# Will this change to a Trainium2 kernel pass its check?

The kernel runs 3 model parts in a row (pe, gru, lumina) on the 8 cores of one Trainium2 chip. It is written with Tile and Bass and kept as a source tree under src/, which a build step joins into one file. The check builds it, runs it in the instruction-level simulator with the race detector on, and compares the outputs with a reference. The source before the change passes.

## The change

~~~diff
--- a/src/common/rope.py
+++ b/src/common/rope.py
@@ -1,5 +1,12 @@
 from concourse import mybir
 ALU = mybir.AluOpType
+def load(stream, queue, source, csrow, j, blocks):
+    tickets, tile = [], 0
+    for at, w in blocks:
+        src = source[at : at + 128 * w, :].rearrange("(p n) d -> p n d", n=w)
+        tickets.append(stream.load(queue, csrow[:, j, tile : tile + w, :], src))
+        tile += w
+    return tickets
 def duplicate(nc, csrow, out, n):
     made = []
     for j in range(2):
@@ -7,4 +14,6 @@
             dst = out[:, j, :, 64 * h : 64 * h + 64].rearrange("p n (i two) -> p n i two", two=2)
             made.append(nc.scalar.copy(dst, csrow[:, j, :, :].unsqueeze(3).broadcast_to([128, n, 32, 2])))
     return made
+def transpose(nc, dup, j, tile, w, n, ident, ps):
+    return nc.tensor.matmul(ps[:, n :: w] if w > 1 else ps, lhsT=dup[:, j, tile, :], rhs=ident, start=True, stop=True, skip_group_check=True)
 
--- a/src/lumina/qkv.py
+++ b/src/lumina/qkv.py
@@ -7,11 +7,9 @@
     rope.duplicate(nc, t["lcs"], t["lcsdup"], 2)
     for j, out in enumerate(("cosL", "sinL")):
         for n in range(2):
-            ps = a.bank_bf(2 + j, 128, at=128 * n)
-            nc.tensor.transpose(ps, t["lcsdup"][:, j, n, :], k.ident)
-        for n in range(2):
-            dst = t[out][:, :].rearrange("p (s m i) -> p s m i", s=8, m=2)[:, :, :, n::2]
-            nc.vector.tensor_copy(dst, a.bank_bf(2 + j, 128, at=128 * n).rearrange("p (m s u) -> p s m u", m=2, s=8))
+            rope.transpose(nc, t["lcsdup"], j, n, 2, n, k.ident, a.bank(2 + j, 256))
+        dst = t[out][:, :].rearrange("p (s m i) -> p s m i", s=8, m=2)
+        nc.vector.tensor_copy(dst, a.bank(2 + j, 256).rearrange("p (m s i) -> p s m i", m=2, s=8))
 def project(nc, a, t, k):
     nc.gpsimd.tensor_copy(t["hn2"][:, :, :].rearrange("p q (s i) -> p s q i", s=8), t["hn_all"][:, :, :, :])
     w, h = t["lwqkv"], t["hn2"]
--- a/src/pe/load.py
+++ b/src/pe/load.py
@@ -1,4 +1,5 @@
 from concourse import bass
+from src.common import rope
 from src.pe import config as c
 VECS = (("pe_b_q", 0, 1), ("pe_b_k", 1, 1), ("pe_g_m", 2, 8), ("pe_b_m", 10, 8), ("pe_b_up", 18, 32))
 BC = ("pe_ls_a", "pe_b_o", "pe_ls_m", "pe_b_down")
@@ -9,7 +10,7 @@
     for i in range(c.TILES):
         k["x", i] = stream.load(sp, t["x"][:, i, :], x[:, i, :])
     k["gb"] = [stream.load(act, t["gb_a"][:, j, :], ins[name].rearrange("(p j) -> p j", j=8)) for j, name in enumerate(("pe_g_a", "pe_b_a"))]
-    k["cs"] = [stream.load(act, t["csrow"][:, j, :, :], ins[name].rearrange("(p n) d -> p n d", n=c.TILES)) for j, name in enumerate(("pe_cos", "pe_sin"))]
+    k["cs"] = [x for j, name in enumerate(("pe_cos", "pe_sin")) for x in rope.load(stream, act, ins[name], t["csrow"], j, ((0, 4), (512, 4), (1024, 2)))]
     k["w"] = [stream.load(act, t["wraw"][:, m, :, :], ins[name].rearrange("(p j) n -> p j n", j=8)) for m, name in enumerate(("pe_w_q", "pe_w_k", "pe_w_v"))]
     k["bv"] = stream.load(act, t["bvraw"][:, :], ins["pe_b_v"][:].partition_broadcast(1))
     k["vec"] = [stream.load(act, t["vrow"][row : row + n, :], ins[name].rearrange("(c p) -> c p", p=128)) for name, row, n in VECS]
--- a/src/pe/proj.py
+++ b/src/pe/proj.py
@@ -5,6 +5,7 @@
 def bc(t, own, j):
     return t["bc_" + own][0 : OWN[own], j, :]
 def fold_scale(nc, t, s, stream, tk):
+    s.ro.wait(nc.gpsimd, 6)
     stream.need(nc.gpsimd, tk["bc"][0])
     for ch in range(c.K):
         stream.need(nc.gpsimd, tk["w_o"][ch // 4])
--- a/src/pe/qkv.py
+++ b/src/pe/qkv.py
@@ -11,22 +11,27 @@
         stream.need(nc.scalar, ticket)
     for made in rope.duplicate(nc, t["csrow"], t["csdup"], c.TILES):
         s.cd.up(made)
+BLOCKS = ((0, 4, 2, 6, 0), (512, 4, 3, 7, 0), (1024, 2, 4, 5, 0))
 def table_transposes(nc, a, t, k, s):
     s.cd.wait(nc.tensor, 4)
     s.be.wait(nc.tensor, 2)
     for j in range(2):
-        for n in range(c.TILES):
-            ps = a.bank_bf(4 + 2 * j + n // 8, 128, at=128 * (n % 8))
-            last = nc.tensor.transpose(ps, t["csdup"][:, j, n, :], k.ident)
+        tile = 0
+        for at, w, *banks in BLOCKS:
+            for n in range(w):
+                last = rope.transpose(nc, t["csdup"], j, tile, w, n, k.ident, a.bank(banks[j], 128 * w))
+                tile += 1
         s.ct.up(last)
 def table_copies(nc, a, t, s):
     for j, out in enumerate(("cosT", "sinT")):
         s.ct.wait(nc.scalar, j + 1)
-        s.cs.up(nc.scalar.copy(t[out][:, :].rearrange("d (p n) -> d n p", n=c.TILES), a.bank_bf(4 + 2 * j, 1280).rearrange("d (n p) -> d n p", n=c.TILES)))
+        nc.scalar.copy(t[out][:, 0:1024], a.bank(BLOCKS[0][2 + j], 1024))
+        s.cs.up(nc.scalar.copy(t[out][:, 1024:1280], a.bank(BLOCKS[2][2 + j], 256)))
 def project(nc, a, t, s, m):
     col, at, n, _ = unit(m)
     s.ws.wait(nc.tensor, 8)
     s.ht.wait(nc.tensor, (at + n) // 128)
+    s.cs.wait(nc.tensor, 2)
     s.qb.wait(nc.tensor, m - 1)
     ps = a.bank(2 + m % 2, n)
     for ch in range(c.K):
--- a/src/schedule.py
+++ b/src/schedule.py
@@ -30,6 +30,7 @@
     k.early(nc)
     stream = Stream(tc)
     tk = front.section(tc, a, t, k, ins, stream)
+    tc.no_sync_barrier()
     load.own_rows(nc, t, ins, pid)
     k.late(nc)
     exchange.scatter(tc, [(t["recv_g"][:, :, :], t["send_g"][:, :, :]), (t["recv_e"][:, :, :], t["send_e"][:, :, :])])
~~~

## Review

The diff moves the table transposes in src/pe/qkv.py to plain matmuls into fp32 banks and adds waits on cs and ro. This look opens the whole of src/pe/qkv.py: which engine waits and increments each of these semaphores, and which banks do the units of project use?

~~~text
$ cat -n src/pe/qkv.py | sed -n '1,75p'
1	from concourse import mybir
2	from src.common import rope
3	from src.pe import config as c
4	AF = mybir.ActivationFunctionType
5	ALU = mybir.AluOpType
6	def unit(m):
7	    at, n = c.GROUPS[m // 2]
8	    return (0 if m % 2 else 1), at, n, ("QT" if m % 2 else "KT")
9	def duplicate(nc, t, s, stream, tk):
10	    for ticket in tk["cs"]:
11	        stream.need(nc.scalar, ticket)
12	    for made in rope.duplicate(nc, t["csrow"], t["csdup"], c.TILES):
13	        s.cd.up(made)
14	def table_transposes(nc, a, t, k, s):
15	    s.cd.wait(nc.tensor, 4)
16	    s.be.wait(nc.tensor, 2)
17	    for j in range(2):
18	        for n in range(c.TILES):
19	            ps = a.bank_bf(4 + 2 * j + n // 8, 128, at=128 * (n % 8))
20	            last = nc.tensor.transpose(ps, t["csdup"][:, j, n, :], k.ident)
21	        s.ct.up(last)
22	def table_copies(nc, a, t, s):
23	    for j, out in enumerate(("cosT", "sinT")):
24	        s.ct.wait(nc.scalar, j + 1)
25	        s.cs.up(nc.scalar.copy(t[out][:, :].rearrange("d (p n) -> d n p", n=c.TILES), a.bank_bf(4 + 2 * j, 1280).rearrange("d (n p) -> d n p", n=c.TILES)))
26	def project(nc, a, t, s, m):
27	    col, at, n, _ = unit(m)
28	    s.ws.wait(nc.tensor, 8)
29	    s.ht.wait(nc.tensor, (at + n) // 128)
30	    s.qb.wait(nc.tensor, m - 1)
31	    ps = a.bank(2 + m % 2, n)
32	    for ch in range(c.K):
33	        last = nc.tensor.matmul(ps, lhsT=t["wqkv"][:, col, ch, :], rhs=t["hT"][:, ch, at : at + n], start=ch == 0, stop=ch == c.K - 1)
34	    s.pj.up(last)
35	def add_bias(nc, a, t, s, m):
36	    col, at, n, _ = unit(m)
37	    s.be.wait(nc.scalar, 2)
38	    s.pj.wait(nc.scalar, m + 1)
39	    s.qb.up(nc.scalar.activation(t["qk0"][:, col, at : at + n], a.bank(2 + m % 2, n), AF.Identity, bias=t["beff"][:, col : col + 1]))
40	def rotate(nc, a, t, k, s, m):
41	    col, at, n, _ = unit(m)
42	    s.qb.wait(nc.tensor, m + 1)
43	    s.cs.wait(nc.tensor, 2)
44	    s.t1.wait(nc.tensor, m - 1)
45	    s.rt.up(nc.tensor.matmul(a.bank(4 + m % 2, n), lhsT=k.rot, rhs=t["qk0"][:, col, at : at + n], start=True, stop=True))
46	def combine(nc, a, t, s, m):
47	    col, at, n, out = unit(m)
48	    cols = slice(at, at + n)
49	    tmp, dst = t["rope_tmp"][:, m % 2, 0:n], t[out][:, cols]
50	    s.cs.wait(nc.vector, 2)
51	    s.qb.wait(nc.vector, m + 1)
52	    nc.vector.tensor_tensor(out=dst, in0=t["qk0"][:, col, cols], in1=t["cosT"][:, cols], op=ALU.mult)
53	    s.rt.wait(nc.vector, m + 1)
54	    s.t1.up(nc.vector.tensor_tensor(out=tmp, in0=a.bank(4 + m % 2, n), in1=t["sinT"][:, cols], op=ALU.mult))
55	    s.t1.wait(nc.vector, m + 1)
56	    s.ro.up(nc.vector.tensor_tensor(out=dst, in0=dst, in1=tmp, op=ALU.add))
57	def values(nc, a, t, s, v):
58	    s.ws.wait(nc.tensor, 8)
59	    s.ht.wait(nc.tensor, 2 * v + 2)
60	    s.cs.wait(nc.tensor, 2)
61	    s.vv.wait(nc.tensor, v - 1)
62	    for i in range(2):
63	        ps = a.bank(6 + v % 2, 128, at=128 * i)
64	        for ch in range(c.K):
65	            nc.tensor.matmul(ps, lhsT=t["hT"][:, ch, 128 * (2 * v + i) : 128 * (2 * v + i) + 128], rhs=t["wqkv"][:, 2, ch, :], start=ch == 0, stop=False)
66	        last = nc.tensor.matmul(ps, lhsT=t["ones"][0:1, :], rhs=t["bvrow"][:, :], start=False, stop=True)
67	    s.pv.up(last)
68	def store_values(nc, a, t, s, v):
69	    s.pv.wait(nc.scalar, v + 1)
70	    out = t["V"][:, 2 * v : 2 * v + 2, :].rearrange("p n (x d) -> p n x d", x=3)[:, :, 0::2, :]
71	    s.vv.up(nc.scalar.copy(out, a.bank(6 + v % 2, 256).rearrange("p (n x d) -> p n x d", n=2, x=2)))
~~~

Project uses banks 2 and 3, rotate 4 and 5, values 6 and 7; by BLOCKS in the diff the tables now occupy every bank from 2 to 7. This look, from a.bank in src/pe/qkv.py, lists which places in src/ take a PSUM bank and how a.bank is defined: who else lies in banks 2 to 7?

~~~text
$ grep -rnE 'bank\(|bank_bf\(|def bank|psum|PSUM' src
src/pe/proj.py:25:                last = nc.tensor.matmul(a.bank(n, rows=slice(0, 96)), lhsT=t["recv_g"][:, ch, :], rhs=t["w_o"][:, ch, 512 * n : 512 * n + 512], start=ch == 0, stop=ch == 7)
src/pe/proj.py:30:                last = nc.tensor.matmul(a.bank(2, rows=slice(64 * n, 64 * n + 64)), lhsT=t["recv_e"][:, ch, :], rhs=t["w_o"][:, ch, 512 * n : 512 * n + 512], start=ch == 0, stop=ch == 7)
src/pe/proj.py:37:    s.xa.up(nc.vector.tensor_tensor(out=xb, in0=a.bank(n if own == "g" else 2, rows=rows), in1=xb, op=ALU.add))
src/pe/mlp.py:19:    ps = a.bank(UP_BANKS[m % 4], 160)
src/pe/mlp.py:25:    s.ge.up(nc.scalar.activation(t["hid"][:, m, :], a.bank(UP_BANKS[m % 4], 160), AF.Gelu_apprx_tanh, bias=t["vec"][:, 18 + m : 19 + m]))
src/pe/mlp.py:32:        last = nc.tensor.matmul(a.bank(2 + n, rows=slice(0, 96)), lhsT=t["hid"][:, m, 0:96], rhs=t["w_down"][:, m, 512 * n : 512 * n + 512], start=i == 0, stop=i == M - 1)
src/pe/mlp.py:37:        last = nc.tensor.matmul(a.bank(6, rows=slice(64 * n, 64 * n + 64)), lhsT=t["hid"][:, m, 96:160], rhs=t["w_down"][:, m, 512 * n : 512 * n + 512], start=i == 0, stop=i == M - 1)
src/pe/mlp.py:45:    s.fy.up(nc.vector.tensor_tensor(out=tmp, in0=a.bank(2 + n if own == "g" else 6, rows=rows), in1=bc(t, own, 2)[:, cols], op=ALU.mult))
src/pe/ln_m.py:25:    s.fm.up(norm.fold_mix(nc, a.bank(3, 2), k.mix2, mv(t, "e")))
src/pe/ln_m.py:28:    s.fo.up(nc.vector.tensor_copy(mv(t, "e"), a.bank(3, 2)))
src/pe/ln_m.py:45:            ps = a.bank_bf(4 + ch // 5, 96, at=128 * (ch % 5))
src/pe/ln_m.py:53:            last = nc.tensor.transpose(a.bank_bf(3 - j // 2, 128, at=128 * (j % 2)), h[:, 128 * j : 128 * j + 128], k.ident)
src/pe/ln_m.py:67:            scale(nc, t, s, eng, ch, t["h2T"][:, ch, 0:96], a.bank_bf(4 + ch // 5, 96, at=128 * (ch % 5)))
src/pe/ln_m.py:72:                scale(nc, t, s, eng, 4 * f + j, t["h2T"][:, 4 * f + j, 96:160], a.bank_bf(3 - j // 2, 64, at=128 * (j % 2) + 64 * f))
src/pe/ln_a.py:13:    s.vt.up(nc.tensor.transpose(a.bank_bf(7, 64)[:, 0:50], t["vrow"][:, :], k.ident[0:50, 0:50]))
src/pe/ln_a.py:16:    s.vec.up(nc.vector.tensor_copy(t["vec"][:, 0:50], a.bank_bf(7, 64)[:, 0:50]))
src/pe/ln_a.py:24:            pe.matmul(a.bank(6, 1, at=m), lhsT=t["wraw"][:, m, ch, :], rhs=b_a[:, ch : ch + 1], start=ch == 0, stop=ch == c.K - 1)
src/pe/ln_a.py:25:    row = a.bank(6, 128, rows=slice(0, 1), at=64)
src/pe/ln_a.py:32:    s.be.up(nc.vector.tensor_tensor(out=t["beff"][:, 0:2], in0=a.bank(6, 2), in1=t["vec"][:, 0:2], op=ALU.add))
src/pe/ln_a.py:33:    s.be.up(nc.vector.tensor_copy(t["bvrow"][:, :], a.bank(6, 128, rows=slice(0, 1), at=64)))
src/pe/ln_a.py:62:    ps, h = a.bank_bf(i % 2), t["hrow"][:, i % 2, :]
src/pe/ln_a.py:68:    ps = a.bank_bf(i % 2).rearrange("p (c r) -> p c r", c=c.K)
src/pe/attention.py:25:        last = nc.tensor.matmul(a.bank((u + h) % 3, w), lhsT=t["QT"][head(h), q], rhs=t["KT"][head(h), at : at + w], start=True, stop=True)
src/pe/attention.py:31:        s.mx.up(attend.maxima(nc, a.bank((use(p) + h) % 3, CHUNKS[p % 3][1]), t["mx"][:, i % 2, h, p % 3 : p % 3 + 1]))
src/pe/attention.py:40:    ps = a.bank_bf(u % 3, 256, rows=slice(0, 65))
src/pe/attention.py:47:    s.mx.up(nc.vector.tensor_copy(t["nmT"][0:65, BLOCKS[b] : BLOCKS[b] + Q], a.bank_bf(u % 3, 256, rows=slice(0, 65))))
src/pe/attention.py:60:            nc.tensor.matmul(a.bank(pair + h, Q, at=Q * kt), lhsT=t["KT"][head(h), keys], rhs=t["QT"][head(h), q], start=kt == 0, stop=False, skip_group_check=True)
src/pe/attention.py:64:        last = nc.tensor.matmul(a.bank(pair + h).rearrange("p (n q) -> p n q", n=2), lhsT=t["ones"][r, :], rhs=both, start=False, stop=True, skip_group_check=True)
src/pe/attention.py:69:    s.ex.up(nc.scalar.activation(t["PT"][:, n % 3, :], a.bank(4 + 2 * (n % 2), 1024), AF.Exp, scale=c.SCALE))
src/pe/attention.py:78:            last = nc.tensor.matmul(a.bank(3, Q, at=Q * h), lhsT=t["V"][:, j, 64 * h : 64 * h + 128], rhs=t["PT"][:, n % 3, 512 * h + Q * kt : 512 * h + Q * kt + Q],
src/pe/attention.py:86:        s.ln.up(attend.log_sums(nc, a.bank(3, Q, rows=head(1 - h), at=Q * h), rc[head(h)]))
src/pe/attention.py:93:        ps, rc = a.bank(3, Q, rows=head(h), at=Q * h), t["rc"][head(h), b % 2, :]
src/pe/qkv.py:19:            ps = a.bank_bf(4 + 2 * j + n // 8, 128, at=128 * (n % 8))
src/pe/qkv.py:25:        s.cs.up(nc.scalar.copy(t[out][:, :].rearrange("d (p n) -> d n p", n=c.TILES), a.bank_bf(4 + 2 * j, 1280).rearrange("d (n p) -> d n p", n=c.TILES)))
src/pe/qkv.py:31:    ps = a.bank(2 + m % 2, n)
src/pe/qkv.py:39:    s.qb.up(nc.scalar.activation(t["qk0"][:, col, at : at + n], a.bank(2 + m % 2, n), AF.Identity, bias=t["beff"][:, col : col + 1]))
src/pe/qkv.py:45:    s.rt.up(nc.tensor.matmul(a.bank(4 + m % 2, n), lhsT=k.rot, rhs=t["qk0"][:, col, at : at + n], start=True, stop=True))
src/pe/qkv.py:54:    s.t1.up(nc.vector.tensor_tensor(out=tmp, in0=a.bank(4 + m % 2, n), in1=t["sinT"][:, cols], op=ALU.mult))
src/pe/qkv.py:63:        ps = a.bank(6 + v % 2, 128, at=128 * i)
src/pe/qkv.py:71:    s.vv.up(nc.scalar.copy(out, a.bank(6 + v % 2, 256).rearrange("p (n x d) -> p n x d", n=2, x=2)))
(87 lines in all)
~~~

The listing was cut at 40 of 87 lines, so the bank definition and the lumina users are unseen; it pointed to src/pe/ln_a.py lines 13 to 33 for banks 6 and 7. Hazards so far: tables over ln_a results in 6 and 7, project over tables in 2 and 3. Who waits on and counts be, vt and vec there?

~~~text
$ cat -n src/pe/ln_a.py | sed -n '1,72p'
1	from concourse import mybir
2	from src.common import norm
3	from src.pe import config as c
4	AF = mybir.ActivationFunctionType
5	ALU = mybir.AluOpType
6	def gain(nc, t, s, stream, tk):
7	    for ticket in tk["gb"]:
8	        stream.need(nc.vector, ticket)
9	    s.vec.up(nc.vector.tensor_copy(t["vec"][:, 50:58], t["gb_a"][:, 0, :]))
10	def vectors(nc, a, t, k, s, stream, tk):
11	    for ticket in tk["vec"]:
12	        stream.need(nc.tensor, ticket)
13	    s.vt.up(nc.tensor.transpose(a.bank_bf(7, 64)[:, 0:50], t["vrow"][:, :], k.ident[0:50, 0:50]))
14	def store_vectors(nc, a, t, s):
15	    s.vt.wait(nc.vector, 1)
16	    s.vec.up(nc.vector.tensor_copy(t["vec"][:, 0:50], a.bank_bf(7, 64)[:, 0:50]))
17	def biases(nc, a, t, s, stream, tk):
18	    pe = nc.tensor
19	    for ticket in tk["gb"] + tk["w"] + [tk["bv"]]:
20	        stream.need(pe, ticket)
21	    b_a = t["gb_a"][:, 1, :]
22	    for m in range(2):
23	        for ch in range(c.K):
24	            pe.matmul(a.bank(6, 1, at=m), lhsT=t["wraw"][:, m, ch, :], rhs=b_a[:, ch : ch + 1], start=ch == 0, stop=ch == c.K - 1)
25	    row = a.bank(6, 128, rows=slice(0, 1), at=64)
26	    for ch in range(c.K):
27	        pe.matmul(row, lhsT=b_a[:, ch : ch + 1], rhs=t["wraw"][:, 2, ch, :], start=ch == 0, stop=False)
28	    s.bm.up(pe.matmul(row, lhsT=t["ones"][0:1, 0:1], rhs=t["bvraw"][:, :], start=False, stop=True))
29	def store_biases(nc, a, t, s):
30	    s.bm.wait(nc.vector, 1)
31	    s.vec.wait(nc.vector, 2)
32	    s.be.up(nc.vector.tensor_tensor(out=t["beff"][:, 0:2], in0=a.bank(6, 2), in1=t["vec"][:, 0:2], op=ALU.add))
33	    s.be.up(nc.vector.tensor_copy(t["bvrow"][:, :], a.bank(6, 128, rows=slice(0, 1), at=64)))
34	def scale_weights(nc, t, s, stream, tk, eng, chunks):
35	    s.vec.wait(eng, 1)
36	    for ticket in tk["w"]:
37	        stream.need(eng, ticket)
38	    for ch in chunks:
39	        out, w, g = t["wqkv"][:, :, ch, :], t["wraw"][:, :, ch, :], t["vec"][:, 50 + ch : 51 + ch]
40	        if eng is nc.scalar:
41	            s.ws.up(eng.activation(out, w, AF.Copy, scale=g))
42	        else:
43	            s.ws.up(eng.tensor_scalar(out, w, g, None, ALU.mult))
44	def stats(nc, t, s, stream, tk, i):
45	    stream.need(nc.vector, tk["x", i])
46	    raw = t["raw"][:, i % 2, :]
47	    for j in range(2):
48	        s.st.up(nc.vector.bn_stats(out=raw[:, 6 * j : 6 * j + 6], in_=t["x"][:, i, 512 * j : 512 * j + 512]))
49	def aggregate(nc, t, s, i):
50	    s.st.wait(nc.vector, 2 * i + 2)
51	    s.ag.up(nc.vector.bn_aggr(out=t["mv"][:, i, :], in_=t["raw"][:, i % 2, :]))
52	def rstd(nc, t, k, s, i):
53	    s.ag.wait(nc.gpsimd, i + 1)
54	    s.rs.up(norm.rstd(nc, t["mv"][:, i, 1:2], t["rs"][:, i : i + 1], k.mhalf[:, 0:1], c.EPS, s.ve))
55	def normalize(nc, t, s, i):
56	    s.rs.wait(nc.vector, i + 1)
57	    s.tr.wait(nc.vector, i - 1)
58	    s.hr.up(norm.normalize(nc, t["hrow"][:, i % 2, :], t["x"][:, i, :], t["mv"][:, i, 0:1], t["rs"][:, i : i + 1]))
59	def transpose(nc, a, t, k, s, i):
60	    s.hr.wait(nc.tensor, i + 1)
61	    s.ht.wait(nc.tensor, i - 1)
62	    ps, h = a.bank_bf(i % 2), t["hrow"][:, i % 2, :]
63	    for ch in range(c.K):
64	        last = nc.tensor.transpose(ps[:, 128 * ch : 128 * ch + 128], h[:, ch :: c.K], k.ident)
65	    s.tr.up(last)
66	def evacuate(nc, a, t, s, i):
67	    s.tr.wait(nc.scalar, i + 1)
68	    ps = a.bank_bf(i % 2).rearrange("p (c r) -> p c r", c=c.K)
69	    s.ht.up(nc.scalar.copy(t["hT"][:, :, 128 * i : 128 * i + 128], ps))
~~~

These lines do not show the order in which the pe stages are called. This look, from table_transposes, table_copies and fold_scale in the diff, asks where each is called.

~~~text
$ grep -rnE 'table_transposes|table_copies|fold_scale|qkv\.|front\.section|own_rows|csrow|csdup|ro\.|cosT|def bank|no_sync_barrier' src
src/pe/proj.py:7:def fold_scale(nc, t, s, stream, tk):
src/pe/front.py:34:                qkv.table_transposes(nc, a, t, k, s)
src/pe/front.py:36:                qkv.values(nc, a, t, s, i)
src/pe/front.py:38:                qkv.project(nc, a, t, s, UNIT[op](i))
src/pe/front.py:40:                qkv.rotate(nc, a, t, k, s, UNIT[op.upper()](i))
src/pe/front.py:43:                qkv.duplicate(nc, t, s, stream, tk)
src/pe/front.py:49:                qkv.table_copies(nc, a, t, s)
src/pe/front.py:51:                qkv.store_values(nc, a, t, s, i)
src/pe/front.py:53:                qkv.add_bias(nc, a, t, s, UNIT[op](i))
src/pe/front.py:70:                qkv.combine(nc, a, t, s, UNIT[op.upper()](i))
src/pe/front.py:73:        s.ro.wait(nc.sync, 6)
src/pe/front.py:76:        proj.fold_scale(nc, t, s, stream, tk)
src/pe/plan.py:9:    "csrow": ("A", 62464, (128, 2, 10, 32), BF),
src/pe/plan.py:13:    "csdup": ("D", 19456, (128, 2, 10, 128), BF),
src/pe/plan.py:22:    "cosT": ("D", 4096, (128, 1280), BF),
src/pe/attention.py:20:        s.ro.wait(nc.tensor, 6)
src/pe/load.py:12:    k["cs"] = [stream.load(act, t["csrow"][:, j, :, :], ins[name].rearrange("(p n) d -> p n d", n=c.TILES)) for j, name in enumerate(("pe_cos", "pe_sin"))]
src/pe/load.py:17:def own_rows(nc, t, ins, pid):
src/pe/qkv.py:12:    for made in rope.duplicate(nc, t["csrow"], t["csdup"], c.TILES):
src/pe/qkv.py:14:def table_transposes(nc, a, t, k, s):
src/pe/qkv.py:20:            last = nc.tensor.transpose(ps, t["csdup"][:, j, n, :], k.ident)
src/pe/qkv.py:22:def table_copies(nc, a, t, s):
src/pe/qkv.py:23:    for j, out in enumerate(("cosT", "sinT")):
src/pe/qkv.py:52:    nc.vector.tensor_tensor(out=dst, in0=t["qk0"][:, col, cols], in1=t["cosT"][:, cols], op=ALU.mult)
src/pe/qkv.py:56:    s.ro.up(nc.vector.tensor_tensor(out=dst, in0=dst, in1=tmp, op=ALU.add))
src/schedule.py:32:    tk = front.section(tc, a, t, k, ins, stream)
src/schedule.py:33:    load.own_rows(nc, t, ins, pid)
src/schedule.py:67:    l_qkv.tables(nc, a, t, k)
src/schedule.py:70:    l_qkv.project(nc, a, t, k)
src/schedule.py:71:    l_qkv.norm_and_turn(nc, a, t, k)
src/common/arena.py:34:    def bank(self, i, cols=BANK, rows=slice(0, 128), at=0):
src/common/arena.py:39:    def bank_bf(self, i, cols=2 * BANK, rows=slice(0, 128), at=0):
src/common/rope.py:3:def duplicate(nc, csrow, out, n):
src/common/rope.py:8:            made.append(nc.scalar.copy(dst, csrow[:, j, :, :].unsqueeze(3).broadcast_to([128, n, 32, 2])))
src/lumina/plan.py:26:    "lcsdup": ("B", 57344, (128, 2, 2, 128), BF),
src/lumina/qkv.py:7:    rope.duplicate(nc, t["lcs"], t["lcsdup"], 2)
src/lumina/qkv.py:11:            nc.tensor.transpose(ps, t["lcsdup"][:, j, n, :], k.ident)
~~~

ln_a.py lines 29 to 33 put the two be increments on the vector engine behind the reads of bank 6, and the wait of 2 on be in table_transposes covers those. The grep placed the calls in src/pe/front.py lines 34 to 76. In what order do tensor, scalar and gpsimd run these stages, and does any wait close a circle?

~~~text
$ cat -n src/pe/front.py | sed -n '1,80p'
1	from src.common.sems import sems
2	from src.common.warm import warm
3	from src.lumina import load as l_load
4	from src.pe import attention, ln_a, load, proj, qkv
5	from src.pe import config as c
6	PE = "H X T0 B T1 T2 T3 C K0 T4 Q0 T5 k0 V0 T6 q0 V1 T7 K1 T8 Q1 T9 k1 V2 q1 V3 K2 Q2 k2 V4 q2"
7	ACT = "D W T0 T1 T2 T3 C K0 T4 Q0 T5 V0 T6 V1 T7 K1 T8 Q1 T9 V2 V3 K2 Q2 V4"
8	DVE = "A S0 G0 S1 N0 X G1 W S2 N1 B G2 S3 N2 G3 S4 N3 G4 S5 N4 G5 S6 N5 G6 k0 S7 N6 G7 q0 S8 N7 G8 S9 N8 G9 N9 k1 q1 k2 q2"
9	UNIT = {"K": lambda g: 2 * g, "Q": lambda g: 2 * g + 1}
10	def steps(order):
11	    for step in order.split():
12	        yield step[0], int(step[1:] or 0)
13	def section(tc, a, t, k, ins, stream):
14	    nc = tc.nc
15	    s = sems(tc, "pf", "vt vec bm be ws st ag ve rs hr tr ht cd ct cs pj qb rt t1 ro pv vv s mx nm nt st2 ex po ln rc nd pp wo fin")
16	    done = {}
17	    a.used.clear()
18	    with tc.tile_critical(name="pe_front", done=done):
19	        tk = load.first(nc, t, ins, stream)
20	        nc.scalar.preload_act_table_set("natural_log_exp_and_others")
21	        tk |= load.second(nc, t, ins, stream)
22	        for i in range(c.TILES):
23	            ln_a.rstd(nc, t, k, s, i)
24	        for op, i in steps(PE):
25	            if op == "T":
26	                ln_a.transpose(nc, a, t, k, s, i)
27	            elif op == "H":
28	                warm(nc, a, t, 12)
29	            elif op == "X":
30	                ln_a.vectors(nc, a, t, k, s, stream, tk)
31	            elif op == "B":
32	                ln_a.biases(nc, a, t, s, stream, tk)
33	            elif op == "C":
34	                qkv.table_transposes(nc, a, t, k, s)
35	            elif op == "V":
36	                qkv.values(nc, a, t, s, i)
37	            elif op in "KQ":
38	                qkv.project(nc, a, t, s, UNIT[op](i))
39	            else:
40	                qkv.rotate(nc, a, t, k, s, UNIT[op.upper()](i))
41	        for op, i in steps(ACT):
42	            if op == "D":
43	                qkv.duplicate(nc, t, s, stream, tk)
44	            elif op == "W":
45	                ln_a.scale_weights(nc, t, s, stream, tk, nc.scalar, range(4))
46	            elif op == "T":
47	                ln_a.evacuate(nc, a, t, s, i)
48	            elif op == "C":
49	                qkv.table_copies(nc, a, t, s)
50	            elif op == "V":
51	                qkv.store_values(nc, a, t, s, i)
52	            else:
53	                qkv.add_bias(nc, a, t, s, UNIT[op](i))
54	        for op, i in steps(DVE):
55	            if op == "S":
56	                ln_a.stats(nc, t, s, stream, tk, i)
57	            elif op == "G":
58	                ln_a.aggregate(nc, t, s, i)
59	            elif op == "N":
60	                ln_a.normalize(nc, t, s, i)
61	            elif op == "W":
62	                ln_a.scale_weights(nc, t, s, stream, tk, nc.vector, range(4, 8))
63	            elif op == "A":
64	                ln_a.gain(nc, t, s, stream, tk)
65	            elif op == "X":
66	                ln_a.store_vectors(nc, a, t, s)
67	            elif op == "B":
68	                ln_a.store_biases(nc, a, t, s)
69	            else:
70	                qkv.combine(nc, a, t, s, UNIT[op.upper()](i))
71	        attention.programs(nc, a, t, k, s)
72	        s.vv.wait(nc.sync, 5)
73	        s.ro.wait(nc.sync, 6)
74	        tk["w_down"] = load.down(nc, t, ins, stream, 1)
75	        tk |= l_load.modulation(nc, t, ins, stream)
76	        proj.fold_scale(nc, t, s, stream, tk)
77	        for eng in (nc.vector, nc.scalar, nc.tensor, nc.gpsimd):
78	            s.fin.up(eng.drain(fusable=True))
79	        done[(s.fin.sem, 4)] = a.touched()
80	    return tk
~~~

front.py lines 6 to 7 put C ahead of K0 on both tensor and scalar, so the new cs wait in project follows the evacuations T0 to T3 and closes no circle. Open: the loads grow from two to six tickets. From stream.load in the diff, what do load and need count, and on which semaphore?

~~~text
$ grep -rnE . src/common
src/common/norm.py:1:from concourse import mybir
src/common/norm.py:2:ALU = mybir.AluOpType
src/common/norm.py:3:def fold_in(nc, mv):
src/common/norm.py:4:    return nc.vector.scalar_tensor_tensor(mv[:, 1:2], mv[:, 0:1], mv[:, 0:1], mv[:, 1:2], ALU.mult, ALU.add)
src/common/norm.py:5:def fold_mix(nc, ps, mix, mv):
src/common/norm.py:6:    return nc.tensor.matmul(ps, lhsT=mix, rhs=mv, start=True, stop=True)
src/common/norm.py:7:def fold_out(nc, mv):
src/common/norm.py:8:    return nc.vector.scalar_tensor_tensor(mv[:, 1:2], mv[:, 0:1], mv[:, 0:1], mv[:, 1:2], ALU.mult, ALU.subtract)
src/common/norm.py:9:def rstd(nc, var, out, mhalf, eps, sem, sign=1.0):
src/common/norm.py:10:    if sign == 1.0:
src/common/norm.py:11:        first = nc.gpsimd.tensor_scalar(out, var, eps, None, ALU.add)
src/common/norm.py:12:    else:
src/common/norm.py:13:        first = nc.gpsimd.tensor_scalar(out, var, sign, eps, ALU.mult, ALU.add)
src/common/norm.py:14:    sem.wait(nc.gpsimd, sem.up(first))
src/common/norm.py:15:    return nc.gpsimd.tensor_tensor(out=out, in0=out, in1=mhalf, op=ALU.pow)
src/common/norm.py:16:def normalize(nc, out, x, mean, r):
src/common/norm.py:17:    return nc.vector.tensor_scalar(out, x, mean, r, ALU.subtract, ALU.mult)
src/common/warm.py:1:def warm(nc, a, t, n, bank=7, times=4):
src/common/warm.py:2:    ones = t["ones"][:, :].unsqueeze(1).broadcast_to([128, times, 128])
src/common/warm.py:3:    for _ in range(n):
src/common/warm.py:4:        last = nc.tensor.matmul(a.bank(bank, 128 * times).rearrange("p (n c) -> p n c", n=times), lhsT=t["ones"][:, :], rhs=ones, start=True, stop=True)
src/common/warm.py:5:    return last
src/common/arena.py:1:from concourse import mybir
src/common/arena.py:2:BF = mybir.dt.bfloat16
src/common/arena.py:3:F32 = mybir.dt.float32
src/common/arena.py:4:SIZE = {BF: 2, F32: 4}
src/common/arena.py:5:REGIONS = {"A": (0, 65536), "B": (65536, 65536), "C": (131072, 16384), "D": (147456, 65344)}
src/common/arena.py:6:TOTAL = 212800
src/common/arena.py:7:BANK = 512
src/common/arena.py:8:class Tensors(dict):
src/common/arena.py:9:    def __init__(self, used):
src/common/arena.py:10:        super().__init__()
src/common/arena.py:11:        self.used = used
src/common/arena.py:12:    def __getitem__(self, name):
src/common/arena.py:13:        self.used.add(name)
src/common/arena.py:14:        return super().__getitem__(name)
src/common/arena.py:15:class Arena:
src/common/arena.py:16:    def __init__(self, nc):
src/common/arena.py:17:        self.nc = nc
src/common/arena.py:18:        base = -(-nc.sbuf_base // 32) * 32
(198 lines in all)
~~~

That listing stopped at src/common/arena.py line 18 and did not show load or need; it did show warm writing bank 7 by default from the tensor engine, and front.py line 6 puts that step, H, ahead of X. This look opens src/common/stream.py, from stream.load: which semaphore does each ticket use, and can different loads meet one count?

~~~text
$ cat -n src/common/stream.py | sed -n '1,60p'
1	DEPTH = 12
2	class Stream:
3	    def __init__(self, tc):
4	        self.tc = tc
5	        self.rings = {}
6	        self.seen = {}
7	    def load(self, queue, out, in_):
8	        key = str(queue.engine)
9	        if key not in self.rings:
10	            self.rings[key] = [0, [self.tc.alloc_semaphore(f"load_{key.split('.')[-1]}_{i}") for i in range(DEPTH)]]
11	        ring = self.rings[key]
12	        turn, sem = ring[0] // DEPTH, ring[1][ring[0] % DEPTH]
13	        if turn:
14	            queue.wait_ge(sem, 16 * turn)
15	        queue.dma_start(out=out, in_=in_).then_inc(sem, 16)
16	        ring[0] += 1
17	        return sem, 16 * (turn + 1)
18	    def need(self, engine, ticket):
19	        sem, value = ticket
20	        key = (str(engine.engine), sem.num)
21	        if value > self.seen.get(key, 0):
22	            engine.wait_ge(sem, value)
23	            self.seen[key] = value
~~~

stream.py lines 7 to 17 give each ring twelve semaphores and a wait before reuse, so a ticket stays exact, but four extra act loads move each later load of the act ring four places on. This look opens src/pe/load.py, named by the diff: how many act loads precede and follow the tables?

~~~text
$ cat -n src/pe/load.py | sed -n '1,40p'
1	from concourse import bass
2	from src.pe import config as c
3	VECS = (("pe_b_q", 0, 1), ("pe_b_k", 1, 1), ("pe_g_m", 2, 8), ("pe_b_m", 10, 8), ("pe_b_up", 18, 32))
4	BC = ("pe_ls_a", "pe_b_o", "pe_ls_m", "pe_b_down")
5	def first(nc, t, ins, stream):
6	    k = {}
7	    act, sp = nc.scalar, nc.sync
8	    x = ins["pe_x"].rearrange("(n p) d -> p n d", p=128)
9	    for i in range(c.TILES):
10	        k["x", i] = stream.load(sp, t["x"][:, i, :], x[:, i, :])
11	    k["gb"] = [stream.load(act, t["gb_a"][:, j, :], ins[name].rearrange("(p j) -> p j", j=8)) for j, name in enumerate(("pe_g_a", "pe_b_a"))]
12	    k["cs"] = [stream.load(act, t["csrow"][:, j, :, :], ins[name].rearrange("(p n) d -> p n d", n=c.TILES)) for j, name in enumerate(("pe_cos", "pe_sin"))]
13	    k["w"] = [stream.load(act, t["wraw"][:, m, :, :], ins[name].rearrange("(p j) n -> p j n", j=8)) for m, name in enumerate(("pe_w_q", "pe_w_k", "pe_w_v"))]
14	    k["bv"] = stream.load(act, t["bvraw"][:, :], ins["pe_b_v"][:].partition_broadcast(1))
15	    k["vec"] = [stream.load(act, t["vrow"][row : row + n, :], ins[name].rearrange("(c p) -> c p", p=128)) for name, row, n in VECS]
16	    return k
17	def own_rows(nc, t, ins, pid):
18	    g = ins["pe_x"][c.FIRST :, :].rearrange("(t s) d -> t s d", t=c.STEPS)
19	    for s in range(c.STEPS):
20	        nc.sync.dma_start(out=t["xo_g"][16 * s : 16 * s + 16, :], in_=g[s, bass.ds(pid * 16, 16), :])
21	    for n in range(2):
22	        nc.sync.dma_start(out=t["xo_e"][64 * n : 64 * n + 64, :], in_=ins["pe_x"][bass.ds(pid * 64, 64), 512 * n : 512 * n + 512])
23	def second(nc, t, ins, stream):
24	    k = {}
25	    k["bc"] = [stream.load(nc.sync, t["bc_g"][:, j, :], ins[name][:].partition_broadcast(128)) for j, name in enumerate(BC)]
26	    k["bc_e"] = []
27	    for n in range(2):
28	        for ticket in k["bc"]:
29	            stream.need(nc.sync, ticket)
30	        k["bc_e"].append(stream.load(nc.sync, t["bc_e"][64 * n : 64 * n + 64, :, :], t["bc_g"][64 * n : 64 * n + 64, :, 512 * n : 512 * n + 512]))
31	    w_o, w_up = (ins[n].rearrange("(c p) n -> p c n", p=128) for n in ("pe_w_o", "pe_w_up"))
32	    k["w_o"] = [stream.load(nc.sync, t["w_o"][:, 4 * m : 4 * m + 4, :], w_o[:, 4 * m : 4 * m + 4, :]) for m in range(2)]
33	    k["w_up"] = [stream.load(nc.sync, t["w_up"][:, m, :], w_up[:, m, :]) for m in range(8)]
34	    return k
35	def down(nc, t, ins, stream, part):
36	    w = ins["pe_w_down"].rearrange("(c p) n -> p c n", p=128)
37	    return [stream.load(nc.sync, t["w_down"][:, 4 * m : 4 * m + 4, :], w[:, 4 * m : 4 * m + 4, :]) for m in range(4 * part, 4 * part + 4)]
~~~

src/pe/load.py lines 11 to 15 give act thirteen loads before and seventeen now; loads 12 to 16 wait on loads 0 to 4, issued earlier on act, so no circle opens there. Next the barrier that the diff adds in src/schedule.py: what do the libraries say no_sync_barrier orders?

~~~text
$ grep -rnE no_sync_barrier lib/concourse
(library or docs, not printed)
~~~

The grep pointed to lib/concourse/tile_rust.pyi lines 823 and 824, where a comment above the stub continues a longer description. This look reads it: does the barrier of the diff only fix the order of scheduling?

~~~text
$ cat -n lib/concourse/tile_rust.pyi | sed -n '775,850p'
(library or docs, not printed)
~~~

tile_rust.pyi lines 821 to 823 describe the barrier, outside a tile_critical body, as an order on all engines between what its basic block traced earlier and what comes later, made without waits; where a strict barrier is traced later, loops, branches and block() bodies coming after the strict one lose that order unless no_sync_barrier is called again behind it. Open: lumina tables grow from 512 to 1024 bytes in banks 2 and 3. From l_qkv.tables in src/schedule.py, what is traced around it that could hold those banks live?

~~~text
$ cat -n src/schedule.py | sed -n '20,80p'
20	from src.pe.plan import PLAN as PE_PLAN
21	def run(tc, ins, outs):
22	    nc = tc.nc
23	    pid = nc.sync.partition_id()
24	    a = Arena(nc)
25	    k = Consts(tc, a)
26	    t = a.place(PE_PLAN)
27	    a.place(LUMINA_EARLY)
28	    for name, value in (("ones", 1.0), ("nmx", 0.0), ("V", 1.0)):
29	        nc.vector.memset(t[name][:], value)
30	    k.early(nc)
31	    stream = Stream(tc)
32	    tk = front.section(tc, a, t, k, ins, stream)
33	    load.own_rows(nc, t, ins, pid)
34	    k.late(nc)
35	    exchange.scatter(tc, [(t["recv_g"][:, :, :], t["send_g"][:, :, :]), (t["recv_e"][:, :, :], t["send_e"][:, :, :])])
36	    back.section(tc, a, t, k, ins, stream, tk)
37	    flat = mod.gather(tc, t)
38	    pe_out.send(tc, t, outs[0])
39	    gru_layer(tc, a, k, t, ins, outs)
40	    lumina_layer(tc, a, k, t, ins, outs, flat)
41	def gru_layer(tc, a, k, t, ins, outs):
42	    nc = tc.nc
43	    a.place(GRU_PLAN)
44	    nc.gpsimd.memset(t["ghb"][:, :], 0.0)
45	    gru_load.weights(nc, t, ins)
46	    gru_load.small(nc, t, ins)
47	    gru_load.last_rows(nc, t, t["y_g"])
48	    drive.inputs(nc, a, t, k, t["y_g"])
49	    drive.state(nc, a, t, k)
50	    for s in range(6):
51	        recur.step(nc, a, t, k, s)
52	    gru_out.early(nc, a, t, t["y_g"])
53	    gru_out.last(nc, a, t)
54	    gru_out.send(tc, t, outs[1])
55	def lumina_layer(tc, a, k, t, ins, outs, flat):
56	    nc = tc.nc
57	    a.place(LUMINA_PLAN)
58	    nc.vector.memset(t["lV"][:, :, :, :], 1.0)
59	    nc.vector.memset(t["lnmx"][:, :, :, :], 0.0)
60	    l_load.projections(nc, t, ins)
61	    mod.spread(tc, a, t, k, flat)
62	    l_load.weights(nc, t, ins)
63	    fold.head_vectors(nc, a, t, k)
64	    fold.biases(nc, a, t)
65	    fold.projections(nc, t)
66	    fold.mlp(nc, a, t)
67	    l_qkv.tables(nc, a, t, k)
68	    ln.first(nc, a, t, k)
69	    exchange.gather(tc, t["hn_all"][:, :, :, :], t["hn_own"][:, :, :], "R p q i -> S p R q i")
70	    l_qkv.project(nc, a, t, k)
71	    l_qkv.norm_and_turn(nc, a, t, k)
72	    l_attention.attention(nc, a, t, k)
73	    for s, rows in ((0, slice(0, 128)), (1, slice(0, 64))):
74	        exchange.scatter(tc, [(t["lrecv"][rows, s, :, :], t["lsend"][rows, s, :, :])])
75	    l_proj.project(nc, a, t)
76	    ln.second(nc, a, t, k)
77	    exchange.gather(tc, t["lh2_all"][:, :, :, :], t["lh2_own"][:, :, :], "R p q i -> S p R q i")
78	    l_mlp.hidden(nc, a, t)
79	    l_mlp.down(nc, a, t)
80	    exchange.scatter(tc, [(t["lpr"][:, :, :], t["lps"][:, :, :])], "R (S i) t f -> S (R i) t f")
~~~

schedule.py line 67 traces the lumina tables outside any critical section shown, with their copies right after the matmuls. Open: interleaved columns, each written with start set, in one bank under skip_group_check. From rope.transpose in the diff, what do the docs say a start does to the other bytes of its bank?

~~~text
$ grep -rnE 'zero region|pending|start=True|skip_group_check|has_written|2 ?KB|is_transpose' docs
(library or docs, not printed)
~~~

docs/trainium-docs/memories/02-psum.md, around lines 13, 111 and 166, answered the question: a start clears the written bits over its bank, in those partition quadrants that its matmul touches, and leaves the data of other columns alone, so interleaved single matmuls keep their results. Arena placement, proj.py beyond its grep lines and the later readers of w_o were not opened. Does the changed kernel pass the check?

## Verdict

1. The change loads the tables in row blocks, transposes them by matmul into fp32 banks 2, 3, 4 and 6, 7, 5, and copies them contiguously. Column w*p+n of a block holds source row at+w*p+n, so the order is natural. In the lumina tables, column 2p+n matches the old n::2 interleave.
2. Interleaved starts: 02-psum.md says that a start clears bits, not data, and each matmul here is a whole sum. Closed.
3. Banks 6 and 7 hold the biases and vectors; ln_a.py:32-33 read bank 6 and raise be to 2; ln_a.py:16 reads bank 7 and raises vec, and ln_a.py:31 waits for vec 2 ahead of lines 32-33. table_transposes waits on be 2. Closed.
4. Banks 2 and 3 are now shared with project, which gains cs 2. rotate (qkv.py:43) and values (qkv.py:60) already wait on cs 2. The uncounted first copy precedes the counted one on scalar; that its completion is thereby covered is likely, combine (qkv.py:52-54) relying on the like on vector.
5. Blocking: front.py:6-7 place C before K0 on tensor and scalar, so no circle. ro reaches 6 through combine, and the rstd work of gpsimd is issued before fold_scale.
6. Loads: act has seventeen instead of thirteen; stream.py:12-17 waits on earlier loads of the same queue. Closed.
7. no_sync_barrier stands outside the critical section of front.py; by the stub comment read above, with its conditions, it orders without waits.
8. The risk that weighs most is step 4, with the unread placement of w_o open; the new ro wait delays fold_scale and likely harms nothing. The kernel likely passes.

Forecast: passes.

## The check

~~~text
tile_stack_pe_gru_lumina.py: 40 modules, 1506 lines
Relative error of output 0 in the simulator: 3.135e-03
Relative error of output 1 in the simulator: 4.352e-03
Relative error of output 2 in the simulator: 4.836e-03
1 passed
~~~

## What the pass rests on

The check passed, so the interleaved loads, the matmul transposes and the shared banks all came out right; it did not show which wait carries that. This patch takes away the cs wait that the change adds to project in src/pe/qkv.py. Does project then overwrite the cosine table in bank 2 before scalar has copied it?

The wait for cs 2 in project keeps the tensor engine off banks 2 and 3 until scalar has copied the cosine blocks out of them. K0 stands right behind the table transposes on tensor, and its other waits are ws 8 and ht 4; scalar raises ht 4 in evacuating T3, before its table copies in C. Without the cs wait nothing read orders the K0 matmuls into bank 2 after the copy of a.bank(2, 1024), so the race detector should report a write against that read.

~~~diff
--- a/src/pe/qkv.py
+++ b/src/pe/qkv.py
@@ -31,7 +31,6 @@
     col, at, n, _ = unit(m)
     s.ws.wait(nc.tensor, 8)
     s.ht.wait(nc.tensor, (at + n) // 128)
-    s.cs.wait(nc.tensor, 2)
     s.qb.wait(nc.tensor, m - 1)
     ps = a.bank(2 + m % 2, n)
     for ch in range(c.K):
~~~

The build likely succeeds and the run should fail with a PsumBankConflict on PSUM bank 2, between a K0 matmul in project and the scalar copy of the cosine table in table_copies.

~~~text
tile_stack_pe_gru_lumina.py: 40 modules, 1505 lines
E   concourse.bass_interp.WorkerRaceCondition: Worker process crashed during simulation: 1 (exit code 1), 2 (exit code 1), 3 (exit code 1), 4 (exit code 1), 5 (exit code 1), 6 (exit code 1), 7 (exit code 1), 8 (exit code 1)
E   Worker 1 raised bass_rust.PsumBankConflict: PSUM bank conflict (core 0): Activation READ(banks23) and the earlier PE WRITE(banks23) both use PSUM bank 2, partitions 0-31, and nothing orders them: the earlier instruction is PE instruction #92 and engine Activation is only synchronized with PE instructions through #80. Two engines may not access one 2048-byte PSUM bank within the same 32-partition quadrant at the same time, reads included and whether or not their bytes overlap (here partitions 0-127 on PE and 0-127 on Activation): the bank is one single-ported RAM per partition and the hardware does not arbitrate. On trn2 the NEFF runs to completion and NRT reports TRAINIUM_NC_ERROR_TYPE_PSUM_COLLISION (NRT_EXEC_COMPLETED_WITH_ERR, code 1004), a colliding read can return corrupted data and a colliding Activation or DVE write is mostly dropped; measured for every pairing of a PE write, an Activation read or write and a DVE read or write in one block, clean across quadrants and across banks. Order the two with a semaphore wait, or put them on different banks. (neuron-cc's scheduler f
E   Prior Instruction I-388 :  PE Matmult out=[dt.float32@banks23_set:[[1024, 128], [1, 512]]] in=[dt.bfloat16@timed_kernel/hT_109_set+1280:[[10240, 128], [1, 512]], dt.bfloat16@timed_kernel/wqkv_111_set+1152:[[3072, 128], [1, 128]]] start_tensor_calc=False stop_tensor_calc=False tile_size=(128, 128) tile_position=(0, 0)  layer=timed_kernel
E   Current Instruction I-630 : ACT TensorCopy wait:S[pf_ct]>=1 out=[dt.bfloat16@timed_kernel/cosT_127_set:[[1280, 128], [1, 1024]]] in=[dt.float32@banks23_set:[[1024, 128], [1, 1024]]]  layer=timed_kernel
E   Prior WRITE AP: PhysicalAccessPattern(ap=[[1024, 128], [1, 512]], offset=0, dtype=dt.float32, dynamic_ap_info=None, memref='banks23', memsetref='banks23_set', shape_register=None, bass_ap=None)
E   Current READ AP: PhysicalAccessPattern(ap=[[1024, 128], [1, 1024]], offset=0, dtype=dt.float32, dynamic_ap_info=None, memref='banks23', memsetref='banks23_set', shape_register=None, bass_ap=None)
E   Prior Instruction Traceback:
E     File "test_sim_stack_pe_gru_lumina.py", line 1161, in test_tile_stack_pe_gru_lumina
E       _rtest()
E     File "test_sim_stack_pe_gru_lumina.py", line 867, in test_tile_stack_pe_gru_lumina
E       _ret = tile_stack_pe_gru_lumina_kernel(tc, ins, outs)
E     File "src/main.py:8, in tile_stack_pe_gru_lumina_kernel
E       schedule__run(tc, ins, outs)
E     File "src/schedule.py:32, in schedule__run
E       tk = pe_front__section(tc, a, t, k, ins, stream)
E     File "src/pe/front.py:38, in pe_front__section
E       pe_qkv__project(nc, a, t, s, pe_front__UNIT[op](i))
E     File "src/pe/qkv.py:37, in pe_qkv__project
E       last = nc.tensor.matmul(ps, lhsT=t["wqkv"][:, col, ch, :], rhs=t["hT"][:, ch, at : at + n], start=ch == 0, stop=ch == pe_config__K - 1)
E   Current Instruction Traceback:
E     File "test_sim_stack_pe_gru_lumina.py", line 1161, in test_tile_stack_pe_gru_lumina
E       _rtest()
E     File "test_sim_stack_pe_gru_lumina.py", line 867, in test_tile_stack_pe_gru_lumina
E       _ret = tile_stack_pe_gru_lumina_kernel(tc, ins, outs)
E     File "src/main.py:8, in tile_stack_pe_gru_lumina_kernel
E       schedule__run(tc, ins, outs)
E     File "src/schedule.py:32, in schedule__run
E       tk = pe_front__section(tc, a, t, k, ins, stream)
E     File "src/pe/front.py:49, in pe_front__section
E       pe_qkv__table_copies(nc, a, t, s)
E     File "src/pe/qkv.py:28, in pe_qkv__table_copies
E       nc.scalar.copy(t[out][:, 0:1024], a.bank(pe_qkv__BLOCKS[0][2 + j], 1024))
E   (The other workers' errors are in this exception's `raised`, and on stderr.)
1 failed
~~~

## Why

In src/pe/qkv.py the change puts cosine table blocks into banks 2 and 3, which project also writes. The added wait for cs 2 in project holds the tensor engine until scalar's table_copies has raised cs twice. With all edits the check passed; with that one wait removed it failed with PsumBankConflict, since nothing ordered a project matmul's write of bank 2 and scalar's later read of it for cosT. The runs do not isolate the other edits, such as the ro wait in fold_scale or the barrier in src/schedule.py.

To carry away: in both passing versions, the writers among project, rotate and values that reused a table bank stood behind a tensor wait for cs 2; once project lost that wait, its write and the table copy in bank 2 were unordered.

Read before the verdict: src/pe/qkv.py:1-75, src/pe/ln_a.py:1-72, src/pe/front.py:1-80, src/common/stream.py:1-60, src/pe/load.py:1-40, lib/concourse/tile_rust.pyi:775-850, src/schedule.py:20-80.
